# Will this change to a Trainium2 kernel pass its check?

The kernel runs 3 model parts in a row (aimv2, helium, llama1b) on the 8 cores of one Trainium2 chip. It is written with Tile and Bass and kept as a source tree under src/, which a build step joins into one file. The check builds it, runs it in the instruction-level simulator with the race detector on, and compares the outputs with a reference. The source before the change passes.

## The change

~~~diff
--- a/src/aimv2/front.py
+++ b/src/aimv2/front.py
@@ -1,13 +1,13 @@
 from src.aimv2 import attend, norm, qkv
 from src.common import pe
 def run(nc, A, L, W, R):
-    norm.gains(nc, A, L, W)
-    pe.warm(nc, A, L, 9)
+    pe.warm(nc, A, L, 13)
     factors = [norm.factor(nc, A, L, W, i) for i in range(4)]
     turned, hT = {}, {}
     def turn(i):
         turned[i] = norm.turn(nc, A, L, W, R, i, norm.rows(nc, A, L, i, factors[i]))
     turn(0)
+    norm.gains(nc, A, L, W)
     pe.warm(nc, A, L, 2)
     turn(1)
     hT[0] = norm.gain(nc, A, L, R, 0, turned[0])
--- a/src/aimv2/loads.py
+++ b/src/aimv2/loads.py
@@ -7,7 +7,7 @@
     x, ident = ins["aimv2_x"], slice(0, 128)
     W.load("consts", table[:, ident], part=A["consts"][:, ident], key="ident", queue=nc.scalar)
     for i in range(4):
-        W.load("a_x", x[config.rows_of(i):config.rows_of(i) + 128, :], part=A["a_x"][:, i, :], key=("a_x", i))
+        W.load("a_x", x[config.rows_of(i):config.rows_of(i) + 128, :], part=A["a_x"][:, i, :], key=("a_x", i), queue=nc.scalar if i % 2 else None)
     for c, g in enumerate(("aimv2_g_a", "aimv2_g_m")):
         W.load("a_g2", ins[g][:].rearrange("(p k) -> p k", k=8), part=A["a_g2"][:, c, :], key=("a_g2", c), queue=nc.scalar)
     for name in ("k", "q", "v"):
--- a/src/aimv2/mlp.py
+++ b/src/aimv2/mlp.py
@@ -22,11 +22,11 @@
         L.dve.last(A[f"a_hid{c}"], A[f"a_sil{c}"])
         L.act.last(A[f"a_sil{c}"])
         L.pe.last(A[f"a_hmT{c}"])
-def down(nc, A, L, R, name):
+def down(nc, A, L, R, name, banks):
     c, first, count = config.PARTS[name]
     w = config.PIECES[c][1]
     n = 64 // w
-    for j in range(count // n):
+    for j in banks:
         bank = R.take(nc.tensor)
         for i in range(n):
             last = pe.group(nc, A.f32(bank)[:, i * 8 * w:(i + 1) * 8 * w],
@@ -34,5 +34,5 @@
         at = L.pe.up(last)
         out = A[f"a_yp{name}"][:, :, j * n:(j + 1) * n, :].rearrange("p s c t -> p c s t")
         evac.leave(nc, A, L, R, "dve" if j % 2 else "act", bank, at, out, A.f32(bank).rearrange("p (c s t) -> p c s t", c=n, s=8))
-    L.ends(A, act=f"a_yp{name}", dve=f"a_yp{name}")
+        L.ends(A, **{"dve" if j % 2 else "act": f"a_yp{name}"})
 
--- a/src/aimv2/norm.py
+++ b/src/aimv2/norm.py
@@ -4,7 +4,7 @@
 ALU = mybir.AluOpType
 def gains(nc, A, L, W):
     W.hold(nc.vector, ("a_g2", 0), ("a_g2", 1))
-    L.dve.up(nc.vector.tensor_copy(out=A["a_g"][:, :, :], in_=A["a_g2"][:, :, :]))
+    L.dve.hold(nc.vector, L.dve.up(nc.vector.tensor_copy(out=A["a_g"][:, :, :], in_=A["a_g2"][:, :, :])))
     L.dve.last(A["a_g2"])
 def factor(nc, A, L, W, i):
     ss = A["a_ss"][:, i:i + 1]
--- a/src/aimv2/stages.py
+++ b/src/aimv2/stages.py
@@ -41,14 +41,13 @@
         L.ends(A, pe="a_wo a_mixS a_sq ones consts", act="a_xrT a_x1 a_sq a_rs eps", dve="a_xrT a_x1 a_xg a_g a_rs")
     for c in range(3):
         K.X.move(K.A[f"a_hmT{c}"][:, :, :, :], K.A[f"a_hm{c}"][:, :, :], repeat="R p k t -> S p R k t")
-    K.resume("last", h_loads.raw("v"), h_loads.output(0, 1, 2))
     with K.section("helium_fold_q") as (nc, A, L, W, R):
         fold.gains(nc, A, L, W)
         fold.chunks(nc, A, L, W, "q", range(6))
         L.ends(A, dve="h_g2 h_g")
         angles.turn(nc, A, L, R)
         pe.warm(nc, A, L, 20)
-def up(K, c, folds):
+def up(K, c, folds, *more):
     with K.section(f"aimv2_up{c}") as (nc, A, L, W, R):
         if c == 2:
             nc.scalar.preload_act_table_set("silu_and_others")
@@ -56,18 +55,23 @@
             hidden.up(nc, A, L, R, c, m)
             for name, ks in folds[m]:
                 fold.chunks(nc, A, L, W, name, ks)
+            if m == 0 and more:
+                L.pe.hold(nc.sync, 1)
+                for load in more:
+                    load(nc, A, W, K.ins)
         if c:
             nc.scalar.preload_act_table_set(norms.TABLES)
         L.ends(A, pe="a_wg a_wu")
-def down(K, name, folds=()):
+def down(K, name, banks=(0, 1), folds=()):
     c, _, count = config.PARTS[name]
     with K.section(f"aimv2_down{name}") as (nc, A, L, W, R):
-        hidden.down(nc, A, L, R, name)
+        hidden.down(nc, A, L, R, name, banks)
         for what, ks in folds:
             fold.chunks(nc, A, L, W, what, ks)
         L.ends(A, pe=f"a_wd a_hid{c}")
-    K.X.move(K.A[f"a_rp{name}"][:, :, :, :], K.A[f"a_yp{name}"][:, :, :, :].rearrange("p s k t -> p (s k t)"), "parts",
-             rearrange="R p (S k t) -> S p R k t", sizes=dict(R=8, S=8, k=count, t=config.PIECES[c][1]))
+    if banks[-1] == 1:
+        K.X.move(K.A[f"a_rp{name}"][:, :, :, :], K.A[f"a_yp{name}"][:, :, :, :].rearrange("p s k t -> p (s k t)"), "parts",
+                 rearrange="R p (S k t) -> S p R k t", sizes=dict(R=8, S=8, k=count, t=config.PIECES[c][1]))
 def close(K, c):
     names = [name for name, (piece, _, _) in config.PARTS.items() if piece == c]
     with K.section(f"aimv2_close{c}") as (nc, A, L, W, R):
--- a/src/common/norms.py
+++ b/src/common/norms.py
@@ -4,14 +4,14 @@
 TABLES = "natural_log_exp_and_others"
 EPS = {1e-5: 0, 1e-6: 1}
 def constants(nc, A, L):
+    L.dve.hold(nc.tensor, L.dve.up(nc.vector.memset(A["zeros"][:, :], 0.0)))
+    L.dve.last(A["zeros"])
     for value, c in EPS.items():
         L.pool.up(nc.gpsimd.memset(A["eps"][:, c:c + 1], value))
     L.pool.up(nc.gpsimd.memset(A["ones"][:, :], 1.0))
-    L.pool.up(nc.gpsimd.memset(A["zeros"][:, :], 0.0))
     L.pool.up(nc.gpsimd.memset(A["row1"][:, :], 1.0))
-    L.pool.last(A["eps"], A["ones"], A["zeros"], A["row1"])
+    L.pool.last(A["eps"], A["ones"], A["row1"])
     L.pool.hold(nc.scalar, L.pool.n)
-    L.pool.hold(nc.tensor, L.pool.n)
 def root(nc, A, L, sums, out, n, eps):
     rows = sums.shape[0]
     a = L.act.up(nc.scalar.activation(out=out, in_=sums, func=ACT.Ln, scale=1.0 / n, bias=A["eps"][0:rows, EPS[eps]:EPS[eps] + 1]))
--- a/src/helium/qkv.py
+++ b/src/helium/qkv.py
@@ -10,27 +10,26 @@
         out = A.f32(bank)[:, c * w:(c + 1) * w].rearrange("p (i r t) -> p r i t", r=8, t=16)
         last = pe.group(nc, out, ((A[name][:, k, at:at + 128], y[:, :, k, :].rearrange("p r (i t) -> p r i t", t=16)) for k in range(8)))
     return bank, L.pe.up(last)
-def first(nc, A, L, R, part):
-    cs = rope.tables(nc, A, L, R, part, rope.factors(nc, A, L, R, part))
+def factors(nc, A, L, R, part):
+    rope.tables(nc, A, L, R, part, rope.factors(nc, A, L, R, part))
+    L.ends(A, dve=f"h_csT h_csr{part} h_rs{part}")
+def keys(nc, A, L, R, part):
     bank, n = product(nc, A, L, R, part, 0)
-    L.dve.hold(nc.vector, cs)
-    d = rope.products(nc, A, L, part, bank, n, 0, 2)
+    rope.products(nc, A, L, part, bank, n, 0, 2)
     R.free(bank, L.dve)
-    L.ends(A, pe="h_fq h_fk", dve=f"h_csT h_csr{part}")
-    return d
-def second(nc, A, L, R, part, d=0):
+    L.ends(A, pe=f"a_yT{part} h_fq h_fk", dve=f"h_csr{part} h_qc{part}")
+def values(nc, A, L, R, part):
     w = 128 * (1 + part)
     bank, n = product(nc, A, L, R, part, 2)
-    rope.sums(nc, A, L, R, part, 0, 2, d)
-    L.dve.hold(nc.vector, d)
-    d = rope.products(nc, A, L, part, bank, n, 2, 3)
-    v = A[f"h_vb{part}"][:, :]
-    n = L.dve.up(nc.vector.tensor_tensor(out=v, in0=A.f32(bank)[:, w:2 * w], in1=A[f"h_rs{part}"][:, :], op=ALU.mult))
+    rope.products(nc, A, L, part, bank, n, 2, 3)
+    L.dve.up(nc.vector.tensor_tensor(out=A[f"h_vb{part}"][:, :], in0=A.f32(bank)[:, w:2 * w], in1=A[f"h_rs{part}"][:, :], op=ALU.mult))
     R.free(bank, L.dve)
-    rope.sums(nc, A, L, R, part, 2, 3, d)
-    L.dve.hold(nc.tensor, n)
+    L.ends(A, pe=f"a_yT{part} h_fq h_fv", dve=f"h_rs{part} h_csr{part} h_qc{part} h_vb{part}")
+def sums(nc, A, L, R, part):
+    v = A[f"h_vb{part}"]
+    for a, b in ((0, 2), (2, 3)):
+        rope.sums(nc, A, L, R, part, a, b, 0)
     evac.turned(nc, A, L, R, "act", [v[:, i * 128:(i + 1) * 128] for i in range(1 + part)], consts.get(A, "ident"),
                 128, 128, A["h_v"][:, part:2 * part + 1, :], "p (i e) -> p i e", e=128)
-    L.ends(A, pe=f"a_yT{part} h_fq h_fv h_qc{part} h_vb{part} consts", act="h_qr h_v",
-           dve=f"h_rs{part} h_csr{part} h_qc{part} h_vb{part}")
+    L.ends(A, pe=f"h_qc{part} h_vb{part} consts", act="h_qr h_v")
 
--- a/src/helium/stages.py
+++ b/src/helium/stages.py
@@ -6,16 +6,18 @@
     with K.section("helium_scout") as (nc, A, L, W, R):
         scouting.run(nc, A, L, R)
     K.X.move(K.A["h_scoutA"][:, :, :, :], K.A["h_scout"][:, :, :], repeat="R p h t -> S p R h t")
-def project(K, p):
-    with K.section(f"helium_qkv{p}") as (nc, A, L, W, R):
-        qkv.second(nc, A, L, R, p, qkv.first(nc, A, L, R, p))
-def project_first(K):
-    with K.section("helium_kq1") as (nc, A, L, W, R):
-        qkv.first(nc, A, L, R, 1)
-        L.ends(A, pe="a_yT1", dve="h_rs1 h_qc1")
-def project_second(K):
-    with K.section("helium_qv1") as (nc, A, L, W, R):
-        qkv.second(nc, A, L, R, 1)
+def factors(K, p):
+    with K.section(f"helium_factors{p}") as (nc, A, L, W, R):
+        qkv.factors(nc, A, L, R, p)
+def keys(K, p):
+    with K.section(f"helium_keys{p}") as (nc, A, L, W, R):
+        qkv.keys(nc, A, L, R, p)
+def values(K, p):
+    with K.section(f"helium_values{p}") as (nc, A, L, W, R):
+        qkv.values(nc, A, L, R, p)
+def sums(K, p):
+    with K.section(f"helium_sums{p}") as (nc, A, L, W, R):
+        qkv.sums(nc, A, L, R, p)
 def touch(K):
     with K.section("helium_touch") as (nc, A, L, W, R):
         scouting.touch(nc, A, L)
--- a/src/llama1b/project.py
+++ b/src/llama1b/project.py
@@ -13,16 +13,18 @@
     L.dve.up(nc.vector.tensor_reduce(out=A["l_s16"][:, :], in_=A["l_sq"][:, :, :].rearrange("p j b -> p b j"), axis=X, op=ALU.add))
     L.ends(A, act="h_x3A l_sq", dve="h_x3A l_h l_g l_sq l_s16")
 def run(nc, A, L, R):
-    other = R.take(nc.tensor)
+    bank, other = R.keep(R.take(nc.tensor)), R.take(nc.tensor)
+    def product(name, first, width):
+        return pe.group(nc, A.f32(bank)[0:16, first:first + width], ((A["l_h"][:, j, :], A[name][:, j, :]) for j in range(16)))
+    product("l_wk", 256, 64)
+    product("l_wv", 320, 64)
     ss = A.f32(other)[0:16, 0:1]
     n = L.pe.up(nc.tensor.matmul(ss, A["l_s16"][:, :], A["l_ones"][:, :], start=True, stop=True))
+    L.pe.up(product("l_wq", 0, 256))
     L.pe.hold(nc.scalar, n)
-    n = norms.root(nc, A, L, ss, A["l_rs"][:, :], 2048, config.EPS)
+    norms.root(nc, A, L, ss, A["l_rs"][:, :], 2048, config.EPS)
     R.free(other, L.act)
-    bank = R.take(nc.tensor)
-    for name, cols in (("l_wk", slice(256, 320)), ("l_wv", slice(320, 384)), ("l_wq", slice(0, 256))):
-        last = pe.group(nc, A.f32(bank)[0:16, cols], ((A["l_h"][:, j, :], A[name][:, j, :]) for j in range(16)))
-    q = L.pe.up(last)
+    L.pe.last(A.banks[bank])
     L.ends(A, pe="l_h l_wq l_wk l_wv l_s16 l_ones", act="l_rs eps")
-    return bank, q, n
+    return bank
 
--- a/src/llama1b/rope.py
+++ b/src/llama1b/rope.py
@@ -2,9 +2,7 @@
 from src.common import consts, evac
 from src.llama1b import config
 ALU = mybir.AluOpType
-def turn(nc, A, L, R, bank, q, rs):
-    L.pe.hold(nc.vector, q)
-    L.act.hold(nc.vector, rs)
+def turn(nc, A, L, R, bank):
     psum, a, b = A.f32(bank)[0:16, :], A["l_a"], A["l_b"]
     x = psum[:, 0:320].rearrange("p (h c e) -> p h c e", h=5, c=2)
     def table(name, c):
--- a/src/llama1b/stages.py
+++ b/src/llama1b/stages.py
@@ -22,7 +22,10 @@
         L.dve.hold(nc.gpsimd, 1)
 def project(K):
     with K.section("llama1b_project") as (nc, A, L, W, R):
-        rope.turn(nc, A, L, R, *projections.run(nc, A, L, R))
+        K.held = projections.run(nc, A, L, R)
+def turn(K):
+    with K.section("llama1b_rope") as (nc, A, L, W, R):
+        rope.turn(nc, A, L, R, K.held)
 def place(K):
     with K.section("llama1b_place") as (nc, A, L, W, R):
         rope.place(nc, A, L, R)
--- a/src/schedule.py
+++ b/src/schedule.py
@@ -13,66 +13,76 @@
     with K.exchanges():
         aimv2.attention(K)
         aimv2.output(K)
-        aimv2.up(K, 0, ((("q", (6,)),), (("q", (7,)),), (("k", (0, 1)),)))
-        aimv2.down(K, "0", (("k", (2, 3)),))
+        aimv2.up(K, 0, ((("q", (6,)),), (("q", (7,)),), (("k", (0, 1)),)), h_loads.raw("v"), h_loads.output(0, 1, 2))
+        aimv2.down(K, "0", folds=(("k", (2, 3)),))
         K.resume("parts", h_loads.output(3), l_loads.weights("k", "v"))
         aimv2.up(K, 1, ((("k", (4, 5, 6)),), (("k", (7,)), ("v", (0, 1))), (("v", (2, 3, 4)),)))
         aimv2.close(K, 0)
-        aimv2.down(K, "10")
+        aimv2.down(K, "10", (0,))
         aimv2.factor(K, 0)
-        aimv2.down(K, "11", (("v", (5, 6, 7)),))
+        aimv2.down(K, "10", (1,))
+        aimv2.down(K, "11", folds=(("v", (5, 6, 7)),))
         helium.touch(K)
         K.resume("parts", l_loads.weights("q"))
         aimv2.up(K, 2, ((), (), ()))
         helium.scout(K)
         aimv2.close(K, 1)
-        aimv2.down(K, "2")
+        aimv2.down(K, "2", (0,))
         aimv2.factor(K, 1)
+        aimv2.down(K, "2", (1,))
         llama.tables(K)
         helium.residual(K, (0,))
         helium.answer(K)
         K.resume("last", l_loads.cache("K"), l_loads.cache("V"), l_loads.output)
-        helium.project(K, 0)
+        helium.factors(K, 0)
+        helium.keys(K, 0)
+        helium.values(K, 0)
+        helium.factors(K, 1)
+        helium.sums(K, 0)
+        helium.keys(K, 1)
         helium.scores(K, 0)
+        helium.values(K, 1)
+        llama.gain(K)
+        llama.project(K)
         helium.divide(K, 0)
         helium.turn_weights(K, 0)
         helium.mix(K, 0)
-        helium.project_first(K)
-        llama.gain(K)
+        llama.turn(K)
+        llama.pairs(K, "K", (0,))
+        llama.keys(K, range(0, 4))
+        helium.sums(K, 1)
+        llama.place(K)
+        llama.pairs(K, "K", (1,))
+        llama.keys(K, range(4, 8))
+        llama.scores(K)
+        helium.scores(K, 1)
         helium.send(K, 0)
-        llama.project(K)
-        helium.project_second(K)
-        llama.pairs(K, "K")
-        llama.keys(K, range(0, 8))
-        llama.place(K)
-        llama.scores(K)
-        for i in (1, 2):
-            helium.scores(K, i)
+        llama.exponents(K)
         helium.divide(K, 1)
+        helium.scores(K, 2)
+        llama.divide(K)
         helium.turn_weights(K, 1)
-        llama.exponents(K)
-        helium.divide(K, 2)
-        llama.pairs(K, "V", (0,))
-        llama.divide(K)
+        llama.turn_weights(K)
         helium.mix(K, 1)
         helium.send(K, 1)
+        for c in (0, 1):
+            llama.pairs(K, "V", (c,))
+        helium.divide(K, 2)
+        llama.mix(K)
         helium.turn_weights(K, 2)
-        llama.turn_weights(K)
-        llama.pairs(K, "V", (1,))
         helium.mix(K, 2)
         helium.send(K, 2)
-        llama.mix(K)
+        llama.output(K)
+        helium.residual(K, (1, 2))
+        helium.output(K, 0)
+        store_block(K, outs, 0, 2)
         aimv2.close(K, 2)
-        helium.residual(K, (1, 2))
-        llama.output(K)
-        helium.output(K, 0)
         aimv2.rows(K)
         for c in range(3):
             aimv2.result(K, c)
         for i in range(4):
             rows = slice(i * 128, (i + 1) * 128)
             store(K, outs[0][rows, :], K.A["a_y0A"][:, i, :])
-        store_block(K, outs, 0, 2)
         helium.output(K, 1)
         helium.output(K, 2)
         store_block(K, outs, 1)
~~~

## Review

Which files does src/ hold, and under which names do the memory placement and stage modules lie?

~~~text
$ wc -l src/*
    1 src/NAME
   34 src/aimv2/attend.py
   42 src/aimv2/close.py
    7 src/aimv2/config.py
   52 src/aimv2/front.py
   31 src/aimv2/loads.py
   37 src/aimv2/mlp.py
   35 src/aimv2/norm.py
   46 src/aimv2/output.py
   26 src/aimv2/plan.py
   22 src/aimv2/qkv.py
   95 src/aimv2/stages.py
  206 src/build.py
   35 src/common/arena.py
   35 src/common/consts.py
    3 src/common/dtypes.py
   23 src/common/evac.py
   54 src/common/exchange.py
   34 src/common/kit.py
   37 src/common/lanes.py
   13 src/common/layout.py
   23 src/common/norms.py
   17 src/common/pe.py
   21 src/common/ring.py
   13 src/common/softmax.py
   27 src/common/stream.py
   11 src/helium/angles.py
   36 src/helium/attend.py
    2 src/helium/config.py
   21 src/helium/fold.py
   21 src/helium/loads.py
   31 src/helium/output.py
   20 src/helium/plan.py
   35 src/helium/qkv.py
   35 src/helium/rope.py
   66 src/helium/scout.py
   52 src/helium/stages.py
   28 src/llama1b/cache.py
    3 src/llama1b/config.py
   26 src/llama1b/loads.py
   24 src/llama1b/mix.py
   26 src/llama1b/output.py
   14 src/llama1b/plan.py
   27 src/llama1b/project.py
   45 src/llama1b/rope.py
   33 src/llama1b/scores.py
   50 src/llama1b/stages.py
   14 src/main.py
   89 src/schedule.py
 1678 total
~~~

The listing showed 49 files, among them src/common/arena.py with 35 lines. How does src/common/arena.py place tiles?

~~~text
$ grep -rnE . src/common/arena.py
1:from src.common import layout
2:from src.common.dtypes import BF, F32
3:BASE = 16512
4:def width(shape, dtype):
5:    n = 2 if dtype == BF else 4
6:    for s in shape[1:]:
7:        n *= s
8:    return (n + 31) // 32 * 32
9:class Arena:
10:    def __init__(self, nc):
11:        self.nc, self.end, self.t, self.ready = nc, BASE, {}, {}
12:        self.banks = [nc.alloc_psum_tensor(f"bank{i}", (128, 512), F32) for i in range(8)]
13:    def place(self, name, shape, dtype=BF):
14:        t = self.nc.alloc_sbuf_tensor_at(name, tuple(shape), dtype, offset=self.end)
15:        self.end += width(shape, dtype)
16:        self.t[name] = t
17:        return t
18:    def plan(self, *tables):
19:        todo = {name: (shape, dtype) for table in tables for name, shape, dtype in table}
20:        for generations in layout.REGIONS:
21:            start = top = self.end
22:            for names in generations:
23:                self.end = start
24:                for name in names:
25:                    self.place(name, *todo.pop(name))
26:                top = max(top, self.end)
27:            self.end = top
28:        for name, (shape, dtype) in todo.items():
29:            self.place(name, shape, dtype)
30:    def __getitem__(self, name):
31:        return self.t[name]
32:    def f32(self, b):
33:        return self.banks[b][:, :]
34:    def bf16(self, b):
35:        return self.banks[b][:, :].bitcast(BF)
~~~

arena.py stacks generations of names from layout.REGIONS at one start. Which names share bytes in src/common/layout.py?

~~~text
$ grep -rnE . src/common/layout.py
1:REGIONS = (
2:    (("a_x", "a_hs", "a_hT", "a_wq", "a_wk", "a_wv", "a_qT", "a_kT", "a_v", "a_mixT"),
3:     ("a_sil0", "a_sil1", "a_sil2", "a_hid0", "a_hid1", "a_hid2", "l_K2", "l_V", "l_wq", "l_wk", "l_wv")),
4:    (("a_p",), ("a_yp0", "a_yp2"), ("a_rows0", "a_rows2")),
5:    (("a_pT",), ("a_yp10", "a_yp11"), ("a_rows1",)),
6:    (("a_wo",), ("l_KT", "l_wo")),
7:    (("h_wq", "h_wk", "h_wv"),
8:     ("h_qc0", "h_vb0", "h_qc1", "h_vb1", "h_qr", "h_p0", "h_p1", "h_p2", "l_pT", "l_dg", "l_vx", "l_M", "l_kn", "l_a", "l_b")),
9:    (("l_K",), ("h_pT1", "h_pT2", "l_p")),
10:    (("a_wg", "a_wu", "a_wd"), ("l_V20", "l_V21", "l_qk", "l_v", "h_rs1", "h_csr1"), ("l_y2",)),
11:    (("a_x1", "a_xg"), ("l_yp",)),
12:    (("h_cs", "h_cs2"), ("h_rs0", "h_csr0", "s_qc", "s_qr", "s_vb", "s_v", "s_p", "s_pT", "s_stat")),
13:)
~~~

layout.py showed l_yp on the bytes of a_x1 and a_xg, and the change moves aimv2.close(K, 2) behind llama.output(K). Does src/aimv2/close.py read a_x1 or a_xg, which llama.output may have overwritten by then?

~~~text
$ cat -n src/aimv2/close.py | sed -n '1,42p'
1	from concourse import mybir
2	from src.aimv2 import config
3	from src.common import consts, evac, norms, pe
4	from src.helium import config as helium
5	ALU = mybir.AluOpType
6	ACT = mybir.ActivationFunctionType
7	def reduce(nc, A, L, R, name):
8	    c, first, count = config.PARTS[name]
9	    at, w = config.PIECES[c]
10	    bank, ks = R.take(nc.tensor), slice(first, first + count)
11	    out = A.f32(bank)[:, 0:128].rearrange("p (k t) -> p k t", k=count)
12	    n = L.pe.up(pe.group(nc, out, ((consts.get(A, "ident"), A[f"a_rp{name}"][:, r, :, :]) for r in range(8))))
13	    L.pe.last(A[f"a_rp{name}"])
14	    L.pe.hold(nc.vector, n)
15	    n = L.dve.up(nc.vector.tensor_tensor(out=A[f"a_y{c}"][:, ks, :], in0=out, in1=A["a_x1"][:, ks, at:at + w], op=ALU.add))
16	    R.free(bank, L.dve)
17	    L.dve.last(A[f"a_y{c}"], A["a_x1"])
18	    return n
19	def squares(nc, A, L, name, at):
20	    c, first, count = config.PARTS[name]
21	    ks = slice(first, first + count)
22	    L.dve.hold(nc.scalar, at)
23	    return L.act.up(nc.scalar.activation(out=A[f"a_ysq{c}"][:, ks, :], in_=A[f"a_y{c}"][:, ks, :], func=ACT.Square))
24	def factor(nc, A, L, R, c, at):
25	    L.act.hold(nc.tensor, at)
26	    bank, sq = R.take(nc.tensor), A[f"a_ysq{c}"]
27	    s = A.f32(bank)[0:1, 0:config.PIECES[c][1]]
28	    L.pe.hold(nc.scalar, L.pe.up(pe.group(nc, s, ((A["ones"][:, 0:1], sq[:, k, :]) for k in range(8)))))
29	    norms.root(nc, A, L, s, A[f"a_yrs{c}"][:, :], 1024, helium.EPS)
30	    R.free(bank, L.act)
31	    L.ends(A, pe=f"a_ysq{c} ones", act=f"a_ysq{c} a_yrs{c} eps")
32	def rows(nc, A, L, R, c):
33	    w, n = config.PIECES[c][1], {}
34	    for h in range(2):
35	        bank = R.take(nc.tensor)
36	        for k in range(8):
37	            last = nc.tensor.matmul(A.f32(bank)[0:w, k::8], A[f"a_y{c}"][:, k, :], consts.get(A, "ident")[:, h * 64:(h + 1) * 64],
38	                                    start=True, stop=True)
39	        n[h] = bank, L.pe.up(last)
40	    for h, (bank, at) in n.items():
41	        evac.leave(nc, A, L, R, "dve" if h else "act", bank, at, A[f"a_rows{c}"][:, h * 512:(h + 1) * 512], A.f32(bank)[0:w, :])
42	    L.ends(A, pe=f"a_y{c} consts", act=f"a_rows{c}", dve=f"a_rows{c}")
~~~

close.py line 15 reads a_x1 as in1 of the tensor_tensor in reduce, for every piece including piece 2, so the writer of l_yp decides that hazard. Where is l_yp written and read over the whole of src/?

~~~text
$ grep -rnE 'l_yp|a_x1|a_xg|l_y2|_sram|"yp' src
src/aimv2/stages.py:41:        L.ends(A, pe="a_wo a_mixS a_sq ones consts", act="a_xrT a_x1 a_sq a_rs eps", dve="a_xrT a_x1 a_xg a_g a_rs")
src/aimv2/output.py:20:    x1 = A["a_x1"][:, ks, :]
src/aimv2/output.py:26:    L.dve.up(nc.vector.tensor_tensor(out=A["a_xg"][:, ks, :], in0=x1, in1=A["a_g"][:, 1, ks].unsqueeze(2).to_broadcast((128, 4, 64)),
src/aimv2/output.py:43:    n = L.dve.up(nc.vector.tensor_tensor(out=A[f"a_hm{c}"][:, :, :], in0=A["a_xg"][:, :, first:first + w],
src/aimv2/close.py:15:    n = L.dve.up(nc.vector.tensor_tensor(out=A[f"a_y{c}"][:, ks, :], in0=out, in1=A["a_x1"][:, ks, at:at + w], op=ALU.add))
src/aimv2/close.py:17:    L.dve.last(A[f"a_y{c}"], A["a_x1"])
src/aimv2/plan.py:11:    ("a_xrT", (128, 8, 64), BF), ("a_x1", (128, 8, 64), F32), ("a_sq", (128, 8, 64), BF), ("a_xg", (128, 8, 64), F32),
src/schedule.py:81:        store(K, outs[2][:, :], K.A["l_y2"][:, :])
src/common/layout.py:10:    (("a_wg", "a_wu", "a_wd"), ("l_V20", "l_V21", "l_qk", "l_v", "h_rs1", "h_csr1"), ("l_y2",)),
src/common/layout.py:11:    (("a_x1", "a_xg"), ("l_yp",)),
src/llama1b/stages.py:47:    K.X.to_first(K.A["l_rp"][:, :], lambda r: [(K.A["l_rp"][16 * r:16 * r + 16, :], K.A["l_yp"][:, :])])
src/llama1b/output.py:6:                     16, 512, A["l_yp"][:, cols])
src/llama1b/output.py:7:    L.ends(A, pe="l_M l_wo", act="l_yp", dve="l_yp")
src/llama1b/output.py:25:        evac.leave(nc, A, L, R, "dve" if n % 2 else "act", bank, at, A["l_y2"][:, cols], out)
src/llama1b/output.py:26:    L.ends(A, pe="l_rp consts", act="l_y2", dve="l_y2")
src/llama1b/plan.py:12:    ("l_dg", (64, 64), BF), ("l_M", (128, 2, 16), BF), ("l_yp", (16, 2048), BF), ("l_rp", (128, 2048), BF), ("l_y2", (16, 2048), BF),
~~~

l_yp (16, 2048) BF is written at src/llama1b/output.py line 6, and plan.py gives a_x1 (128, 8, 64) F32, and layout.py puts both on the same start. Another hazard stands beside a_x1: R.keep(R.take(nc.tensor)) in the changed src/llama1b/project.py holds a bank beyond its section. How do keep, take and free in src/common/ring.py treat a bank that stays kept while later sections take more?

~~~text
$ cat -n src/common/ring.py | sed -n '1,21p'
1	class Ring:
2	    def __init__(self, A, banks):
3	        self.A, self.banks, self.at, self.credit, self.kept = A, banks, 0, {}, set()
4	    def open(self):
5	        self.credit = {}
6	    def take(self, engine):
7	        while self.banks[self.at % len(self.banks)] in self.kept:
8	            self.at += 1
9	        bank = self.banks[self.at % len(self.banks)]
10	        self.at += 1
11	        if bank in self.credit:
12	            lane, n = self.credit.pop(bank)
13	            lane.hold(engine, n)
14	        return bank
15	    def keep(self, bank):
16	        self.kept.add(bank)
17	        return bank
18	    def free(self, bank, lane):
19	        self.kept.discard(bank)
20	        self.credit[bank] = (lane, lane.n)
21	        lane.last(self.A.banks[bank])
~~~

ring.py line 21 names freed banks. Does any page in docs/ describe alloc_sbuf_tensor_at, overlapping tensors or reads of another tensor's bytes?

~~~text
$ grep -rnE 'alloc_sbuf_tensor_at|overlap.*tensor|another tensor|other tensor|uninitiali|manual_schedule' docs
(library or docs, not printed)
~~~

The search pointed to docs/trainium-docs/programming-models/02-tile.md line 154, on aliases by alloc_sbuf_tensor_at. What do the lines of 02-tile.md around there say about aliases?

~~~text
$ cat -n docs/trainium-docs/programming-models/02-tile.md | sed -n '146,192p'
(library or docs, not printed)
~~~

02-tile.md line 154 says, for sections with done=, that tensors which alloc_sbuf_tensor_at put on shared bytes under different names count as aliases, unless the kernel builds their SBTensorHandle itself, and that, in the code around the bodies and where a body begins or ends, Tile orders accesses to them as if they overlapped in a single tensor, even on different bytes. Where does src/ keep banks beyond a section, and who reads K.held?

~~~text
$ grep -rnE 'R\.keep|K\.held|\.kept|to_first|R\.free\(|\.ready' src
src/aimv2/stages.py:95:    K.X.to_first(y0[:, blocks[0]:blocks[-1] + 1, :], pairs)
src/aimv2/norm.py:34:        R.free(bank, L.dve)
src/aimv2/output.py:22:    R.free(bank, L.dve)
src/aimv2/output.py:36:    R.free(bank, L.act)
src/aimv2/mlp.py:16:    R.free(banks[0][0], L.act)
src/aimv2/mlp.py:20:    R.free(banks[1][0], L.dve)
src/aimv2/close.py:16:    R.free(bank, L.dve)
src/aimv2/close.py:30:    R.free(bank, L.act)
src/aimv2/attend.py:4:        lane, n = A.ready[part]
src/aimv2/attend.py:14:    R.free(bank, L.act)
src/aimv2/attend.py:28:    L.act.hold(nc.tensor, A.ready["a_v", 1][1])
src/aimv2/qkv.py:22:    A.ready[TO[name], h] = evac.leave(nc, A, L, R, on, held[name], at[name], out, src, scale)
src/common/kit.py:33:            self.A.ready.clear()
src/common/arena.py:11:        self.nc, self.end, self.t, self.ready = nc, BASE, {}, {}
src/common/evac.py:13:    R.free(bank, lane)
src/common/ring.py:3:        self.A, self.banks, self.at, self.credit, self.kept = A, banks, 0, {}, set()
src/common/ring.py:7:        while self.banks[self.at % len(self.banks)] in self.kept:
src/common/ring.py:16:        self.kept.add(bank)
src/common/ring.py:19:        self.kept.discard(bank)
src/common/exchange.py:28:    def to_first(self, out, pairs):
src/llama1b/stages.py:31:        K.held = scoring.run(nc, A, L, R)
src/llama1b/stages.py:34:        scoring.exponents(nc, A, L, R, *K.held)
src/llama1b/stages.py:47:    K.X.to_first(K.A["l_rp"][:, :], lambda r: [(K.A["l_rp"][16 * r:16 * r + 16, :], K.A["l_yp"][:, :])])
src/llama1b/mix.py:22:    R.free(bank, L.dve)
src/llama1b/mix.py:23:    R.free(bank, L.act)
src/llama1b/project.py:21:    R.free(other, L.act)
src/llama1b/rope.py:18:    R.free(bank, L.dve)
src/llama1b/rope.py:41:    R.free(bank, L.dve)
src/llama1b/scores.py:7:    new, old = R.keep(R.take(nc.tensor)), R.keep(R.take(nc.tensor))
src/llama1b/scores.py:17:    R.free(new, L.dve)
src/llama1b/scores.py:23:    R.free(old, L.act)
src/helium/stages.py:52:    K.X.to_first(y1[:, :, :], lambda r: [(y1[:, r, :], K.A[f"h_y1{i}"][:, :])])
src/helium/output.py:19:    R.free(bank, L.dve)
src/helium/rope.py:20:    R.free(bank, L.dve)
src/helium/scout.py:28:    R.free(banks[0], L.dve)
src/helium/scout.py:32:    R.free(banks[1], L.dve)
src/helium/scout.py:50:    R.free(bank, L.act)
src/helium/attend.py:19:        R.free(bank, L.act)
src/helium/qkv.py:18:    R.free(bank, L.dve)
src/helium/qkv.py:29:    R.free(bank, L.dve)
~~~

The grep over src/ showed R.keep at src/llama1b/scores.py line 7 alone, freed on lines 17 and 23. Do the stubs or other library files name a check of SBUF reads against the tensor that last wrote those bytes?

~~~text
$ grep -rnE 'uninit|last writer|last wrote|written (by|through|under) (a|an|the)? ?(other|another|different)|clobber(ed)? by|stale data|bytes of another|overwrote|use.after.free' lib/concourse
(library or docs, not printed)
~~~

The library search pointed to bass_interp_rust.pyi lines 453 and 1131. Does check_uninitialized_reads cover bytes that another SBUF tensor now holds?

~~~text
$ cat -n lib/concourse/bass_interp_rust.pyi | sed -n '1120,1185p'
(library or docs, not printed)
~~~

In src/llama1b/output.py, does parts write the whole of l_yp?

~~~text
$ cat -n src/llama1b/output.py | sed -n '1,26p'
1	from src.common import consts, evac
2	def parts(nc, A, L, R):
3	    for n in range(4):
4	        cols = slice(n * 512, (n + 1) * 512)
5	        evac.product(nc, A, L, R, "dve" if n % 2 else "act", ((A["l_M"][:, g, :], A["l_wo"][:, g, cols]) for g in range(2)),
6	                     16, 512, A["l_yp"][:, cols])
7	    L.ends(A, pe="l_M l_wo", act="l_yp", dve="l_yp")
8	def residual(nc, A, L, R):
9	    banks = []
10	    for n in range(4):
11	        bank = R.take(nc.tensor)
12	        out = A.f32(bank)[0:16, :].rearrange("b (r q n) -> b r n q", r=2, n=2)
13	        for r in range(2):
14	            for c in range(2):
15	                last = nc.tensor.matmul(out[:, r, c, :], A["h_x3A"][:, 2 * n + r, c, :], consts.get(A, "ident"),
16	                                        start=r == 0 and c == 0, stop=False)
17	        banks.append(bank)
18	    L.pe.up(last)
19	    L.pe.last(A["h_x3A"], A["consts"])
20	    return banks
21	def total(nc, A, L, R, banks):
22	    for n, bank in enumerate(banks):
23	        cols, out = slice(n * 512, (n + 1) * 512), A.f32(bank)[0:16, :]
24	        at = L.pe.up(nc.tensor.matmul(out, consts.get(A, "lane"), A["l_rp"][:, cols], start=False, stop=True))
25	        evac.leave(nc, A, L, R, "dve" if n % 2 else "act", bank, at, A["l_y2"][:, cols], out)
26	    L.ends(A, pe="l_rp consts", act="l_y2", dve="l_y2")
~~~

In bass_interp_rust.pyi the executor has an SBUF shadow, and mem_tensor, for access by the host, raises for an arena tile once another tile has overwritten some of its bytes; src/llama1b/output.py lines 3 to 7 write all 2048 columns of l_yp. Does the check stop at the read of a_x1 in aimv2.close(K, 2)?

## Verdict

1. The change moves aimv2.close(K, 2) from before llama.output(K) to after it. layout.py line 11 places l_yp at the start of a_x1. a_x1 takes 8*64*4 = 2048 bytes a partition, l_yp 2048*2 = 4096 on partitions 0 to 15.
2. output.py lines 3 to 7 (llama1b) write every column of l_yp; close.py line 15 (aimv2) then reads a_x1 on the vector engine for piece 2. Before, the schedule put this read first. Now the write comes first, in a section of its own, and at the edges of sections with done= Tile orders such aliases (02-tile.md line 154), so a race is unlikely: the read meets l_yp's bytes.
3. The stub has an SBUF shadow and, for host access by name, an error when another tile has since written bytes of the arena tile asked for; that engine reads are checked alike is likely, so a bad read is likelier than wrong values.
4. The kept bank in project: ring.py skips kept banks; turn frees it at llama1b/rope.py line 18. With the two of scores.py line 7 no overlap shows, since turn precedes scores.
5. Dropped holds on cs and d: new sections name h_csr, h_rs, h_qc in L.ends. Loads inside up 0 and the fold.py side stay open, weighed low.

Forecast: bad read.

## The check

~~~text
tile_stack_aimv2_helium_llama1b.py: 47 modules, 1538 lines
E   concourse.bass_interp.WorkerFailure: Worker process crashed during simulation: 2 (exit code 1), 5 (exit code 1)
E   Worker 2 raised RuntimeError: Attempt to read data for sbuf tensor timed_kernel/a_x1_159 (id: 71) accessed memory that's potentially conflicting with
E     - timed_kernel/l_yp_161 (debug: Some(OpDebugInfo(OpDebugInfoData { op_name: None, tensorizer_id: None, filename: Some("tile_stack_aimv2_helium_llama1b.py"), lineno: Some(708), bass_funcname: Some("common_arena__Arena.place"), kernel_name: Some("test_tile_stack_aimv2_helium_llama1b:timed_kernel"), 
E    [len(self.mem_ids) = 167]
E   caused by RuntimeError: in instruction I-2601: OpDebugInfo(OpDebugInfoData { op_name: None, tensorizer_id: None, filename: Some("tile_stack_aimv2_helium_llama1b.py"), lineno: Some(162), bass_funcname: Some("aimv2_close__reduce"), kernel_name: Some("test_tile_stack_aimv2_helium_llama1b:timed_kernel"), 
E   (The other workers' errors are in this exception's `raised`, and on stderr.)
1 failed
~~~

## Finding the cause

The message shows aimv2 close.reduce reading a_x1 on bytes that l_yp wrote, as forecast. A place for l_yp beside l_y2 needs room and dead neighbours. Where does src/ name l_V20, l_V21, l_qk, l_v, h_rs1, h_csr1, the aimv2 weights and their shapes?

~~~text
$ grep -rnE 'l_V2|l_qk|"l_v"|h_rs|h_csr|"a_w[gud]"|a_wg|l_y2' src
src/aimv2/stages.py:64:        L.ends(A, pe="a_wg a_wu")
src/aimv2/mlp.py:9:    for name in ("a_wg", "a_wu"):
src/aimv2/mlp.py:33:                            ((A["a_wd"][0:f, m, first + j * n + i::8], A[f"a_hid{c}"][0:f, m, :]) for m, (_, f) in enumerate(config.F_CHUNKS)))
src/aimv2/plan.py:6:    ("a_wo", (128, 8, 1024), BF), ("a_wg", (128, 8, 352), BF), ("a_wu", (128, 8, 352), BF), ("a_wd", (128, 3, 1024), BF),
src/aimv2/loads.py:23:    W.load("a_wg", interleaved(ins["aimv2_w_gate"]))
src/aimv2/loads.py:24:    W.load("a_wu", interleaved(ins["aimv2_w_up"]))
src/aimv2/loads.py:31:        W.load("a_wd", ins["aimv2_w_down"][at:at + w, :], part=A["a_wd"][0:w, m, :], key=("a_wd", m))
src/schedule.py:91:        store(K, outs[2][:, :], K.A["l_y2"][:, :])
src/common/layout.py:10:    (("a_wg", "a_wu", "a_wd"), ("l_V20", "l_V21", "l_qk", "l_v", "h_rs1", "h_csr1"), ("l_y2",)),
src/common/layout.py:12:    (("h_cs", "h_cs2"), ("h_rs0", "h_csr0", "s_qc", "s_qr", "s_vb", "s_v", "s_p", "s_pT", "s_stat")),
src/llama1b/mix.py:12:        values = A[f"l_V2{a // 4}"][:, a % 4, :, :, :]
src/llama1b/mix.py:24:    L.ends(A, pe="l_V20 l_V21 l_pT l_vx l_dg", act="l_M", dve="l_M")
src/llama1b/output.py:25:        evac.leave(nc, A, L, R, "dve" if n % 2 else "act", bank, at, A["l_y2"][:, cols], out)
src/llama1b/output.py:26:    L.ends(A, pe="l_rp consts", act="l_y2", dve="l_y2")
src/llama1b/rope.py:15:    v = L.dve.up(nc.vector.tensor_scalar(out=A["l_v"][:, :], in0=psum[:, 320:384], scalar1=A["l_rs"][:, :], scalar2=None, op0=ALU.mult))
src/llama1b/rope.py:18:    n = L.dve.up(nc.vector.tensor_tensor(out=A["l_qk"][:, :, :], in0=a[:, :, :, :].rearrange("p h c e -> p h (c e)"),
src/llama1b/rope.py:20:    L.ends(A, dve="l_a l_b l_rs l_cos l_sin l_qk l_v")
src/llama1b/rope.py:26:        last = nc.tensor.matmul(ps[:, g * 16:(g + 1) * 16], A["l_qk"][:, g, :], one, start=True, stop=True)
src/llama1b/rope.py:30:    v = L.pe.up(nc.tensor.matmul(vx, consts.get(A, "rep", 16), A["l_v"][:, :], start=True, stop=True))
src/llama1b/rope.py:41:    L.pe.last(A["l_qk"], A["l_v"], A["consts"])
src/llama1b/plan.py:6:    ("l_K", (128, 16, 4, 64), BF), ("l_V", (128, 16, 4, 64), BF), ("l_K2", (128, 8, 4, 2, 64), BF), ("l_V20", (128, 4, 4, 2, 64), BF),
src/llama1b/plan.py:7:    ("l_V21", (128, 4, 4, 2, 64), BF),
src/llama1b/plan.py:10:    ("l_qk", (16, 5, 64), BF), ("l_v", (16, 64), BF), ("l_Q", (128, 8 * config.PITCH), BF), ("l_kn", (128, 8), BF),
src/llama1b/plan.py:12:    ("l_dg", (64, 64), BF), ("l_M", (128, 2, 16), BF), ("l_yp", (16, 2048), BF), ("l_rp", (128, 2048), BF), ("l_y2", (16, 2048), BF),
src/llama1b/cache.py:21:    out = A["l_K2"][:, 4 * c:4 * c + 4, :, :, :] if which == "K" else A[f"l_V2{c}"][:, :, :, :, :]
src/llama1b/cache.py:24:    L.dve.last(A["l_" + which], A["l_K2" if which == "K" else f"l_V2{c}"])
src/helium/rope.py:17:        out=A[f"h_csr{part}"][:, :, here], in0=A["h_csT"][:, :, first + here.start:first + here.stop],
src/helium/rope.py:19:    L.dve.up(nc.vector.tensor_copy(out=A[f"h_rs{part}"][:, here], in_=rs))
src/helium/rope.py:28:        in1=A[f"h_csr{part}"][:, :, :].unsqueeze(2).to_broadcast((128, 2, b - a, w)), op=ALU.mult))
src/helium/plan.py:14:    TENSORS += [(f"h_rs{_p}", (128, _n), F32), (f"h_csr{_p}", (128, 2, _n), F32), (f"h_qc{_p}", (128, 2, 3, _n), BF), (f"h_vb{_p}", (128, _n), BF)]
src/helium/scout.py:21:    x, cs = A.f32(banks[0]), A["h_csr0"]
src/helium/scout.py:31:    v = L.dve.up(nc.vector.tensor_tensor(out=A["s_vb"][:, :], in0=A.f32(banks[1])[:, 0:32], in1=A["h_rs0"][:, 0:32], op=ALU.mult))
src/helium/scout.py:60:    for name in ("h_csr0", "h_rs0", "s_qc", "s_qr", "s_vb", "s_p", "s_pT", "s_stat"):
src/helium/scout.py:66:    L.ends(A, pe="s_qc s_qr s_vb s_v s_p s_pT consts", act="s_v s_p s_stat", dve="s_qc s_qr s_vb s_p s_pT s_stat h_csr0 h_csT h_rs0")
src/helium/qkv.py:15:    L.ends(A, dve=f"h_csT h_csr{part} h_rs{part}")
src/helium/qkv.py:20:    L.ends(A, pe=f"a_yT{part} h_fq h_fk", dve=f"h_csr{part} h_qc{part}")
src/helium/qkv.py:25:    L.dve.up(nc.vector.tensor_tensor(out=A[f"h_vb{part}"][:, :], in0=A.f32(bank)[:, w:2 * w], in1=A[f"h_rs{part}"][:, :], op=ALU.mult))
src/helium/qkv.py:27:    L.ends(A, pe=f"a_yT{part} h_fq h_fv", dve=f"h_rs{part} h_csr{part} h_qc{part} h_vb{part}")
~~~

In src/llama1b/mix.py, which tensors does the last llama1b section ahead of llama.output read, and on which lines?

~~~text
$ cat -n src/llama1b/mix.py | sed -n '1,24p'
1	from src.common import consts, evac, pe
2	def turn(nc, A, L, R):
3	    evac.turned(nc, A, L, R, "act", [A["l_p"][:, j * 128:(j + 1) * 128] for j in range(4)], consts.get(A, "ident", 64)[:, 0:64],
4	                128, 64, A["l_pT"][:, :, :].rearrange("p j t -> p (j t)"))
5	    L.ends(A, pe="l_p consts", act="l_pT")
6	def run(nc, A, L, R):
7	    bank = R.take(nc.tensor)
8	    o = A.f32(bank)
9	    new = A["l_vx"][:, :, :].rearrange("p two e -> p (two e)")
10	    for a in range(8):
11	        cols = slice(8 * a, 8 * a + 8)
12	        values = A[f"l_V2{a // 4}"][:, a % 4, :, :, :]
13	        pairs = [(values[:, j, :, :].rearrange("p two e -> p (two e)"), A["l_pT"][:, j, cols]) for j in range(4)]
14	        last = pe.group(nc, o[:, cols], pairs + [(new, A["l_dg"][:, cols])])
15	    n = L.pe.up(last)
16	    view = o[:, 0:64].rearrange("p (a par gg gp) -> p gg gp a par", a=8, par=2, gg=2)
17	    for par, engine in ((0, nc.vector), (1, nc.scalar)):
18	        L.pe.hold(engine, n)
19	        for gp in range(2):
20	            evac.copy(nc, L, "act" if par else "dve", A["l_M"][gp * 64:gp * 64 + 64, :, par::2],
21	                      view[par * 64:par * 64 + 64, :, gp, :, par])
22	    R.free(bank, L.dve)
23	    R.free(bank, L.act)
24	    L.ends(A, pe="l_V20 l_V21 l_pT l_vx l_dg", act="l_M", dve="l_M")
~~~

Does check.log name other raised workers, other tensor pairs than a_x1 with l_yp, or the instruction's place?

~~~text
$ grep -rnE 'raised|conflicting|Attempt to read|I-2601|warn|Warn' check.log
17:RuntimeError: in instruction I-2601: OpDebugInfo(OpDebugInfoData { op_name: None, tensorizer_id: None, filename: Some("tile_stack_aimv2_helium_llama1b.py"), lineno: Some(162), bass_funcname: Some("aimv2_close__reduce"), kernel_name: Some("test_tile_stack_aimv2_helium_llama1b:timed_
33:RuntimeError: Attempt to read data for sbuf tensor timed_kernel/a_x1_159 (id: 71) accessed memory that's potentially conflicting with
37:RuntimeError: in instruction I-2601: OpDebugInfo(OpDebugInfoData { op_name: None, tensorizer_id: None, filename: Some("tile_stack_aimv2_helium_llama1b.py"), lineno: Some(162), bass_funcname: Some("aimv2_close__reduce"), kernel_name: Some("test_tile_stack_aimv2_helium_llama1b:timed_
53:RuntimeError: Attempt to read data for sbuf tensor timed_kernel/a_x1_159 (id: 71) accessed memory that's potentially conflicting with
70:E   Worker 2 raised RuntimeError: Attempt to read data for sbuf tensor timed_kernel/a_x1_159 (id: 71) accessed memory that's potentially conflicting with
73:E   caused by RuntimeError: in instruction I-2601: OpDebugInfo(OpDebugInfoData { op_name: None, tensorizer_id: None, filename: Some("tile_stack_aimv2_helium_llama1b.py"), lineno: Some(162), bass_funcname: Some("aimv2_close__reduce"), kernel_name: Some("test_tile_stack_aimv2_helium_
74:E   (The other workers' errors are in this exception's `raised`, and on stderr.)
~~~

Now that src/ holds the changed kernel, in which order does src/schedule.py run llama.mix, llama.output, helium.values(K, 1) and aimv2.close(K, 2)?

~~~text
$ cat -n src/schedule.py | sed -n '34,99p'
34	        helium.residual(K, (0,))
35	        helium.answer(K)
36	        K.resume("last", l_loads.cache("K"), l_loads.cache("V"), l_loads.output)
37	        helium.factors(K, 0)
38	        helium.keys(K, 0)
39	        helium.values(K, 0)
40	        helium.factors(K, 1)
41	        helium.sums(K, 0)
42	        helium.keys(K, 1)
43	        helium.scores(K, 0)
44	        helium.values(K, 1)
45	        llama.gain(K)
46	        llama.project(K)
47	        helium.divide(K, 0)
48	        helium.turn_weights(K, 0)
49	        helium.mix(K, 0)
50	        llama.turn(K)
51	        llama.pairs(K, "K", (0,))
52	        llama.keys(K, range(0, 4))
53	        helium.sums(K, 1)
54	        llama.place(K)
55	        llama.pairs(K, "K", (1,))
56	        llama.keys(K, range(4, 8))
57	        llama.scores(K)
58	        helium.scores(K, 1)
59	        helium.send(K, 0)
60	        llama.exponents(K)
61	        helium.divide(K, 1)
62	        helium.scores(K, 2)
63	        llama.divide(K)
64	        helium.turn_weights(K, 1)
65	        llama.turn_weights(K)
66	        helium.mix(K, 1)
67	        helium.send(K, 1)
68	        for c in (0, 1):
69	            llama.pairs(K, "V", (c,))
70	        helium.divide(K, 2)
71	        llama.mix(K)
72	        helium.turn_weights(K, 2)
73	        helium.mix(K, 2)
74	        helium.send(K, 2)
75	        llama.output(K)
76	        helium.residual(K, (1, 2))
77	        helium.output(K, 0)
78	        store_block(K, outs, 0, 2)
79	        aimv2.close(K, 2)
80	        aimv2.rows(K)
81	        for c in range(3):
82	            aimv2.result(K, c)
83	        for i in range(4):
84	            rows = slice(i * 128, (i + 1) * 128)
85	            store(K, outs[0][rows, :], K.A["a_y0A"][:, i, :])
86	        helium.output(K, 1)
87	        helium.output(K, 2)
88	        store_block(K, outs, 1)
89	        llama.total(K)
90	        store_block(K, outs, 2)
91	        store(K, outs[2][:, :], K.A["l_y2"][:, :])
92	def store(K, out, src):
93	    with K.tc.If(K.pid == 0):
94	        K.nc.sync.dma_start(out=out, in_=src)
95	def store_block(K, outs, i, parts=1):
96	    w = 8 // parts
97	    for c in range(parts):
98	        store(K, outs[1][i * 128:(i + 1) * 128, c * w * 256:(c + 1) * w * 256],
99	              K.A[f"h_y1A{i}"][:, c * w:(c + 1) * w, :].rearrange("p r n -> p (r n)"))
~~~

The schedule runs llama.mix at line 71, llama.output at 75 and aimv2.close(K, 2) at 79; mix.py line 24 is the last use of l_V21 that these greps show. Does helium residual in src/helium/output.py read anything that close(K, 2) writes?

~~~text
$ cat -n src/helium/output.py | sed -n '1,31p'
1	from concourse import mybir
2	from src.common import consts, evac, pe
3	ALU = mybir.AluOpType
4	def residual(nc, A, L, R, i, on):
5	    bank, y, at = R.take(nc.tensor), A[f"a_yT{min(i, 1)}"], 16 * max(i - 1, 0)
6	    for n in range(2):
7	        out = A.f32(bank)[:, n * 128:(n + 1) * 128].rearrange("p (r t) -> p r t", r=8)
8	        last = pe.group(nc, out, ((consts.feature(A, m), y[:, :, 2 * m + n, at:at + 16]) for m in range(4)))
9	    lane, _ = evac.leave(nc, A, L, R, on, bank, L.pe.up(last), A[f"h_x2{i}"][:, :, :], A.f32(bank)[:, 0:256].rearrange("p (n t) -> p n t", n=2))
10	    lane.last(A[f"h_x2{i}"])
11	    L.pe.last(A[f"a_yT{min(i, 1)}"], A["pick"])
12	def scout(nc, A, L, R):
13	    bank = R.take(nc.tensor)
14	    out = A.f32(bank)[:, 0:32].rearrange("p (n t) -> p n t", n=2)
15	    for n in range(2):
16	        last = pe.group(nc, out[:, n, :], ((A["h_wo"][:, j, n::2], A["h_scoutA"][:, j // 2, j % 2, :]) for j in range(16)))
17	    L.pe.hold(nc.vector, L.pe.up(last))
18	    L.dve.up(nc.vector.tensor_tensor(out=A["h_x3"][:, :, :], in0=out, in1=A["h_x20"][:, :, 1:32:2], op=ALU.add))
19	    R.free(bank, L.dve)
20	    L.dve.last(A["h_x3"], A["h_x20"])
21	    L.pe.last(A["h_wo"], A["h_scoutA"])
22	def block(nc, A, L, R, i, on):
23	    bank = R.take(nc.tensor)
24	    out = A.f32(bank)[:, 0:256]
25	    for n in range(2):
26	        nc.tensor.matmul(out[:, n::2], A[f"h_x2{i}"][:, n, :], consts.get(A, "ident"), start=n == 0, stop=False)
27	    for j in range(16):
28	        last = nc.tensor.matmul(out, A[f"h_mixA{i}"][:, j // 2, j % 2, :], A["h_wo"][:, j, :], start=False, stop=j == 15)
29	    lane, _ = evac.leave(nc, A, L, R, on, bank, L.pe.up(last), A[f"h_y1{i}"][:, :], out)
30	    lane.last(A[f"h_y1{i}"])
31	    L.pe.last(A["h_wo"], A[f"h_mixA{i}"], A[f"h_x2{i}"], A["consts"])
~~~

Which lines of src/ name l_yp, so that the move of l_yp into the generation of l_y2 meets no second user?

~~~text
$ grep -rnE '"l_yp"|"a_xg"|l_V21|f"l_V|l_\{|"l_" \+' src
src/aimv2/output.py:26:    L.dve.up(nc.vector.tensor_tensor(out=A["a_xg"][:, ks, :], in0=x1, in1=A["a_g"][:, 1, ks].unsqueeze(2).to_broadcast((128, 4, 64)),
src/aimv2/output.py:43:    n = L.dve.up(nc.vector.tensor_tensor(out=A[f"a_hm{c}"][:, :, :], in0=A["a_xg"][:, :, first:first + w],
src/aimv2/plan.py:11:    ("a_xrT", (128, 8, 64), BF), ("a_x1", (128, 8, 64), F32), ("a_sq", (128, 8, 64), BF), ("a_xg", (128, 8, 64), F32),
src/common/layout.py:10:    (("a_wg", "a_wu", "a_wd"), ("l_V20", "l_V21", "l_qk", "l_v", "h_rs1", "h_csr1"), ("l_y2",)),
src/common/layout.py:11:    (("a_x1", "a_xg"), ("l_yp",)),
src/llama1b/stages.py:50:    K.X.to_first(K.A["l_rp"][:, :], lambda r: [(K.A["l_rp"][16 * r:16 * r + 16, :], K.A["l_yp"][:, :])])
src/llama1b/mix.py:12:        values = A[f"l_V2{a // 4}"][:, a % 4, :, :, :]
src/llama1b/mix.py:24:    L.ends(A, pe="l_V20 l_V21 l_pT l_vx l_dg", act="l_M", dve="l_M")
src/llama1b/output.py:6:                     16, 512, A["l_yp"][:, cols])
src/llama1b/output.py:7:    L.ends(A, pe="l_M l_wo", act="l_yp", dve="l_yp")
src/llama1b/plan.py:7:    ("l_V21", (128, 4, 4, 2, 64), BF),
src/llama1b/plan.py:12:    ("l_dg", (64, 64), BF), ("l_M", (128, 2, 16), BF), ("l_yp", (16, 2048), BF), ("l_rp", (128, 2048), BF), ("l_y2", (16, 2048), BF),
src/llama1b/cache.py:20:    W.hold(nc.vector, ("l_" + which, 2 * c), ("l_" + which, 2 * c + 1))
src/llama1b/cache.py:21:    out = A["l_K2"][:, 4 * c:4 * c + 4, :, :, :] if which == "K" else A[f"l_V2{c}"][:, :, :, :, :]
src/llama1b/cache.py:22:    src = A["l_" + which][:, 8 * c:8 * c + 8, :, :].rearrange("p (a two) j e -> p a two j e", two=2)
src/llama1b/cache.py:24:    L.dve.last(A["l_" + which], A["l_K2" if which == "K" else f"l_V2{c}"])
src/llama1b/loads.py:10:            W.load("l_" + which, src[:, part, :, :], part=A["l_" + which][:, part, :, :], key=("l_" + which, c))
~~~

helium/output.py lines 4 to 11 read a_yT0 and a_yT1, so residual needs nothing of close(K, 2); src/ names l_yp as one generation only. The l_y2 generation starts at bytes whose neighbours die at llama.mix. Does the check pass with l_yp placed behind l_y2?

The message names a_x1 read in aimv2 close.reduce (close.py line 15) on bytes last written through l_yp. layout.py line 11 puts l_yp (4096 bytes a partition) over a_x1 (2048) and a_xg. The change moved aimv2.close(K, 2) to schedule line 79, behind llama.output at line 75, whose parts fill l_yp first; the layout was not adjusted. The patch puts l_yp behind l_y2 in the third generation of the weights' region. a_wg alone takes 5632 bytes and a_wu another 5632, so offsets 4096 to 8192 fit and the region does not grow. Those bytes hold l_V21 in the second generation (l_V20 takes 4*4*2*64*2 = 4096, l_V21 the same), last read by llama.mix at line 71, before llama.output.

~~~diff
--- a/src/common/layout.py
+++ b/src/common/layout.py
@@ -7,8 +7,7 @@
     (("h_wq", "h_wk", "h_wv"),
      ("h_qc0", "h_vb0", "h_qc1", "h_vb1", "h_qr", "h_p0", "h_p1", "h_p2", "l_pT", "l_dg", "l_vx", "l_M", "l_kn", "l_a", "l_b")),
     (("l_K",), ("h_pT1", "h_pT2", "l_p")),
-    (("a_wg", "a_wu", "a_wd"), ("l_V20", "l_V21", "l_qk", "l_v", "h_rs1", "h_csr1"), ("l_y2",)),
-    (("a_x1", "a_xg"), ("l_yp",)),
+    (("a_wg", "a_wu", "a_wd"), ("l_V20", "l_V21", "l_qk", "l_v", "h_rs1", "h_csr1"), ("l_y2", "l_yp")),
     (("h_cs", "h_cs2"), ("h_rs0", "h_csr0", "s_qc", "s_qr", "s_vb", "s_v", "s_p", "s_pT", "s_stat")),
 )
 
~~~

The kernel likely passes: a_x1 keeps its own bytes until close(K, 2), and l_yp is written after the last read of l_V21, an order that Tile's alias rule keeps. The remaining risk is a second fault further on in the run, behind the point where the worker stopped.

~~~text
tile_stack_aimv2_helium_llama1b.py: 47 modules, 1537 lines
Relative error of output 0 in the simulator: 3.955e-03
Relative error of output 1 in the simulator: 6.253e-03
Relative error of output 2 in the simulator: 7.592e-03
1 passed
~~~

## Why

In src/common/layout.py, line 11 placed l_yp at the start of a_x1. In src/schedule.py, the change moved aimv2.close(K, 2) from before llama.output(K) to after it. The parts function in src/llama1b/output.py thus filled l_yp before reduce in src/aimv2/close.py, line 15, read a_x1. The failing run named this pair: a_x1 read in aimv2_close__reduce, in potential conflict with l_yp. The next run kept the new schedule and changed only layout.py, putting l_yp behind l_y2 in the last generation of the region of a_wg, and it passed. That isolates the shared placement under the new order.

In these runs, a placement of l_yp on bytes of other tensors held where llama.output came after the last reads of those tensors, and failed where close(K, 2) still had to read a_x1.

Read before the verdict: src/aimv2/close.py:1-42, src/common/ring.py:1-21, docs/trainium-docs/programming-models/02-tile.md:146-192, lib/concourse/bass_interp_rust.pyi:1120-1185, src/llama1b/output.py:1-26.
